# Will this change to a Trainium2 kernel pass its check?

The kernel runs 3 model parts in a row (gpt2xl, stablelm, starcoder3) on the 8 cores of one Trainium2 chip. It is written with Tile and Bass and kept as a source tree under src/, which a build step joins into one file. The check builds it, runs it in the instruction-level simulator with the race detector on, and compares the outputs with a reference. The source before the change passes.

## The change

~~~diff
--- a/src/gpt2xl/plan.py
+++ b/src/gpt2xl/plan.py
@@ -38,22 +38,22 @@
         Item("prob", WIDE, BF16, "qkv1", "att1", bufs=4),
         Item("rec", OWN_HEADS, F32, "qkv1", "att1", bufs=4),
         Item("mix_rows", OWN_HEADS * HD, BF16, "qkv1", "att1", bufs=4),
-        Item("ln2_m", 2, F32, "proj0", "proj1", bufs=2),
-        Item("ln2_bn", 12, F32, "proj0", "proj1", bufs=2),
-        Item("ln2", 4, F32, "proj0", "proj1", bufs=2),
-        Item("ln2_newton", 4, F32, "proj0", "proj1", bufs=2),
-        Item("ln2_rows", 2 * COL, BF16, "proj0", "proj1"),
-        Item("ln2_temp", MAIN_KT * 32, F32, "proj0", "proj1"),
-        Item("ln2_tail_temp", PARTS, F32, "proj0", "proj1"),
+        Item("ln2_m", 2, F32, "proj0", "down0", bufs=2),
+        Item("ln2_bn", 12, F32, "proj0", "down0", bufs=2),
+        Item("ln2", 4, F32, "proj0", "down0", bufs=2),
+        Item("ln2_newton", 4, F32, "proj0", "down0", bufs=2),
+        Item("ln2_rows", 2 * COL, BF16, "proj0", "down0"),
+        Item("ln2_temp", MAIN_KT * 32, F32, "proj0", "down0"),
+        Item("ln2_tail_temp", PARTS, F32, "proj0", "down0"),
     ]
     out += [Item(f"w_up{b}", 4 * UP, BF16, "qkv0", "up1b") for b in range(3)]
     out += [Item(f"w_down{i}", 2 * D, BF16, "qkv0", "down1b") for i in range(3)]
     return out + [Item(f"{n}{h}", T, BF16, "ln1", "att1") for n in "qk" for h in range(OWN_HEADS)]
-LIVES = (("qkv1", "proj0", "att1", "up0", "down0", "up1"), ("att1", "proj1", "proj1", "up1", "down1b", "out3"))
+LIVES = (("qkv1", "proj0", "att1", "up0", "down0", "up1"), ("att1", "proj1", "down0", "up1", "down1b", "out3"))
 def of_chunk(c, att, proj, norm, up, down, end):
     n = c.n
     last_up = "up1b" if c.index else up
-    x1_from, h2_from = ("down0", "down0") if c.index else (proj, norm)
+    x1_from, h2_from = ("up0", "up0") if c.index else (proj, norm)
     rows = [
         ("avg", PARTS, F32, "ln1", norm), ("xg_own", c.width, BF16, "ln1", proj), ("x1", c.width, F32, x1_from, end),
         ("hT", KT * c.tokens, BF16, "ln1", "qkv0" if c.index == 0 else "qkv1"),
--- a/src/phases.py
+++ b/src/phases.py
@@ -1,5 +1,5 @@
 ORDER = (
-    "ln1", "qkv0", "qkv1", "proj0", "att1", "up0", "down0", "proj1", "up1", "gate2", "down2", "up1b", "down1a", "down1b",
+    "ln1", "qkv0", "qkv1", "proj0", "att1", "up0", "proj1", "down0", "up1", "gate2", "down2", "up1b", "down1a", "down1b",
     "qkv3", "att3", "out3", "end",
 )
 INDEX = {name: i for i, name in enumerate(ORDER)}
--- a/src/schedule.py
+++ b/src/schedule.py
@@ -1,4 +1,4 @@
-from src.common.exchange import EXCHANGE, PULL, exchange
+from src.common.exchange import EXCHANGE, PULL
 from src.common.types import PARTS
 from src.common.weave import Lock, Mark, Until, Urgent, interleave, locked, pause, urgent
 from src.gpt2xl import attend, load, mlp, qkv
@@ -16,7 +16,8 @@
 from src.starcoder3 import load as load3
 from src.starcoder3 import out as out3
 from src.starcoder3 import qkv as qkv3
-from src.starcoder3.attend import Attend as Attend3, warm as attend3_tables
+from src.starcoder3.attend import Attend as Attend3
+from src.starcoder3.attend import warm as attend3_tables
 from src.starcoder3.cache import Cache
 from src.starcoder3.norm import Norm as Norm3
 FIRST, SECOND = CHUNKS
@@ -102,6 +103,7 @@
         yield Until("swap1")
         self.mlp[0].prepare()
         yield from s("up0", self.mlp[0].up())
+        yield Until("proj1")
         yield from s("down0", self.mlp[0].down())
         self.finish = [Finish(k, c, o) for c, o in zip(CHUNKS, self.own)]
         yield from locked(self.finish[0].pull, self.mlp[0].part, range(4))
@@ -115,8 +117,6 @@
         self.cache.load_keys(1)
         k.stream.issue(*self.w3.in_loads())
         self.w2.pad()
-        self.mlp2 = Mlp2(k, self.w2, self.stable)
-        self.mlp2.prepare()
         yield from s("gate2", self.mlp2.gate_up())
         yield Mark("gate2")
         yield from s("down2", self.mlp2.down())
@@ -150,15 +150,11 @@
         with k.nc.named_scope("turn3"):
             qkv3.turn(k, new, small.rows3, self.pad, self.cache.keys)
         attend3 = Attend3(k, self.pad, self.cache, new)
-        share, store = out3.Share(k, attend3.own), out3.Store(k)
-        steps = s("att3", attend3.run())
-        yield next(steps)
-        yield next(steps)
+        share, store = out3.Share(k, attend3.own, finish.store(range(2))), out3.Store(k)
+        yield Lock(True)
+        share.exchange.open()
+        yield from s("att3", attend3.run())
         finish.add(range(2))
-        yield from locked(exchange, k, finish.store(range(2)), True)
-        yield Lock(True)
-        share.exchange.open()
-        yield from steps
         share.exchange.send()
         yield Lock(False)
         yield Lock(True)
@@ -197,6 +193,8 @@
         yield Mark("proj1")
         yield from urgent(s("ln2_1", self.norm2[1].run(self.own[1].x1, small.groups, side=True)))
         yield from pause(1.5 * EXCHANGE)
+        self.mlp2 = Mlp2(k, self.w2, self.stable)
+        self.mlp2.prepare()
         self.mlp[1].prepare()
         yield from s("up1", self.mlp[1].up())
         yield Until("down2")
--- a/src/stablelm/plan.py
+++ b/src/stablelm/plan.py
@@ -6,14 +6,14 @@
         Item("avg2_a", PARTS, F32, "ln1", "up1"),
         Item("avg2_b", PARTS, F32, "ln1", "up1"),
         Item("x2", COL, BF16, "ln1", "down1b"),
-        Item("n2_rows", PREV_COL, BF16, "proj1", "up1"),
-        Item("n2_temp", 12 * OWN, F32, "proj1", "up1"),
-        Item("h2s_own", MAIN_KT * OWN, BF16, "proj1", "gate2"),
-        Item("h2s_tail", 4 * OWN, BF16, "proj1", "gate2"),
-        Item("h2s_dup16", OWN, BF16, "proj1", "gate2"),
-        Item("h2s_dup48", OWN, BF16, "proj1", "gate2"),
-        Item("h2s", CORES * MAIN_KT * OWN, BF16, "proj1", "gate2"),
-        Item("h2s_mixed", CORES * OWN, BF16, "proj1", "gate2"),
+        Item("n2_rows", PREV_COL, BF16, "up1", "up1"),
+        Item("n2_temp", 12 * OWN, F32, "up1", "up1"),
+        Item("h2s_own", MAIN_KT * OWN, BF16, "up1", "gate2"),
+        Item("h2s_tail", 4 * OWN, BF16, "up1", "gate2"),
+        Item("h2s_dup16", OWN, BF16, "up1", "gate2"),
+        Item("h2s_dup48", OWN, BF16, "up1", "gate2"),
+        Item("h2s", CORES * MAIN_KT * OWN, BF16, "up1", "gate2"),
+        Item("h2s_mixed", CORES * OWN, BF16, "up1", "gate2"),
         Item("w_in2_dup", 3 * 2 * HID, BF16, "up0", "gate2"),
         Item("w_in2_mixed", 2 * HID, BF16, "up0", "gate2"),
         Item("tanh2", T, F32, "gate2", "gate2", bufs=2),
@@ -25,5 +25,5 @@
     ]
     out += [Item(f"w_in2_{b}", 4 * 2 * HID, BF16, "att1", "gate2") for b in range(3)]
     out += [Item(f"w_down2_{i}", 3 * D, BF16, "up0", "down2") for i in range(2)]
-    return out + [Item("n2_" + n, s, F32, "proj1", "up1") for n, s in (("bn", 12), ("a", 2), ("b", 2), ("stats", 4), ("stats_newton", 4))]
+    return out + [Item("n2_" + n, s, F32, "up1", "up1") for n, s in (("bn", 12), ("a", 2), ("b", 2), ("stats", 4), ("stats_newton", 4))]
 
--- a/src/starcoder3/out.py
+++ b/src/starcoder3/out.py
@@ -15,9 +15,9 @@
         for c in range(4):
             queue.dma_start(self.x[c * SLOT : c * SLOT + B, :], wide[:, ds(k.rank * QC + c * OUT_COL, OUT_COL)])
 class Share:
-    def __init__(self, k, own):
+    def __init__(self, k, own, behind):
         self.every = k.arena.tile("mix3_every", [PARTS, CORES, HEADS, SEQS], BF16)
-        self.exchange = Exchange(k, [gather(self.every[:].rearrange("p r h b -> p r (h b)"), own[:].rearrange("p h b -> p (h b)"), "R p f -> S p R f")])
+        self.exchange = Exchange(k, [gather(self.every[:].rearrange("p r h b -> p r (h b)"), own[:].rearrange("p h b -> p (h b)"), "R p f -> S p R f")], behind=behind)
 class Store:
     def __init__(self, k):
         self.k = k
--- a/src/starcoder3/plan.py
+++ b/src/starcoder3/plan.py
@@ -14,20 +14,20 @@
         Item("k_raw", TILES * PARTS, BF16, "up1", "down1b", bufs=2),
         Item("k_t", PAIRS * (PAST + 4), BF16, "down2", "att3"),
         Item("v3", PAIRS * TILES * PARTS, BF16, "down2", "att3"),
-        Item("n3_rows", PREV // 4, BF16, "up1b", "down1b"),
-        Item("n3_temp", 16 * ODD, F32, "up1b", "down1b"),
-        Item("h3_own", KT * ODD, BF16, "up1b", "qkv3"),
-        Item("h3_every", CORES * KT * ODD, BF16, "up1b", "qkv3"),
-        Item("h3", KT * SLOT, BF16, "up1b", "qkv3"),
-        Item("qkv_own", IN_COL, BF16, "down1b", "att3"),
-        Item("q_rows", CORES * QC, BF16, "down1b", "att3"),
-        Item("k_rows", CORES * KC, BF16, "down1b", "att3"),
-        Item("v_new", SEQS * CORES * KC, BF16, "down1b", "att3"),
-        Item("q_t", (HEADS + KV) * 4, BF16, "down1b", "att3"),
+        Item("n3_rows", PREV // 4, BF16, "down1b", "down1b"),
+        Item("n3_temp", 16 * ODD, F32, "down1b", "down1b"),
+        Item("h3_own", KT * ODD, BF16, "down1b", "qkv3"),
+        Item("h3_every", CORES * KT * ODD, BF16, "down1b", "qkv3"),
+        Item("h3", KT * SLOT, BF16, "down1b", "qkv3"),
+        Item("qkv_own", IN_COL, BF16, "qkv3", "att3"),
+        Item("q_rows", CORES * QC, BF16, "qkv3", "att3"),
+        Item("k_rows", CORES * KC, BF16, "qkv3", "att3"),
+        Item("v_new", SEQS * CORES * KC, BF16, "qkv3", "att3"),
+        Item("q_t", (HEADS + KV) * 4, BF16, "qkv3", "att3"),
         Item("q_pad", PAIRS * SLOT, BF16, "ln1", "att3"),
         Item("p3", TILES * PARTS + 4, BF16, "att3", "att3", bufs=2),
         Item("pt3", (TILES + 1) * PARTS, BF16, "att3", "att3", bufs=2),
-        Item("warm3", 2, F32, "up1b", "qkv3"),
+        Item("warm3", 2, F32, "down1b", "qkv3"),
         Item("high3", 3, F32, "att3", "att3", bufs=2),
         Item("low3", 4, F32, "att3", "att3", bufs=2),
         Item("sums3", 8, F32, "att3", "att3", bufs=2),
@@ -38,5 +38,5 @@
         Item("x3", OUT_COL, BF16, "ln1", "out3"),
         Item("y2_own", OUT_COL, BF16, "out3", "end"),
         Item("y2", CORES * QC, BF16, "out3", "end"),
-    ] + [Item("n3_" + n, s, F32, "up1b", "down1b") for n, s in (("bn", 12), ("m", 2), ("stats", 4), ("stats_newton", 4))]
+    ] + [Item("n3_" + n, s, F32, "down1b", "down1b") for n, s in (("bn", 12), ("m", 2), ("stats", 4), ("stats_newton", 4))]
 
~~~

## Review

The change alters lifetimes in plan files, the phase order and the schedule. Which tracks, marks and waits do lines 81 to 160 of src/schedule.py hold, and where does the third model's exchange stand before the change?

~~~text
$ cat -n src/schedule.py | sed -n '81,160p'
81	        yield Urgent(True)
82	        yield from s("max0", attend.Maxima(k, heads).run(FIRST))
83	        swap = self.swap[0].exchange(side=False, more=self.shared.moves())
84	        yield Lock(True)
85	        swap.open()
86	        yield from s("mix0", attend.Mix(k, FIRST, heads, self.swap[0].sources()).run())
87	        self.wait_swap0 = swap.send()
88	        yield Lock(False)
89	        k.stream.issue(*self.wo.loads()[2:], *(o.load() for o in self.own), *self.small.later_loads(), after=self.wait_swap0)
90	        yield Urgent(False)
91	        yield Mark("swap0")
92	        yield from pause(EXCHANGE)
93	        yield from s("own0", self.shared.attend(FIRST, self.swap[0].shared[HD:PARTS, :]))
94	        yield Urgent(True)
95	        yield from s("proj0", project(k, FIRST, self.wo, self.swap[0], self.own[0]))
96	        self.small.flip()
97	        self.small.rows3.rotation()
98	        yield from urgent(s("ln2_0", self.norm2[0].run(self.own[0].x1, small.groups, side=False)))
99	        self.mlp = [mlp.Mlp(k, c, self.w, n, self.small.later) for c, n in zip(CHUNKS, self.norm2)]
100	        yield Mark("norm0")
101	        yield from pause(EXCHANGE)
102	        yield Until("swap1")
103	        self.mlp[0].prepare()
104	        yield from s("up0", self.mlp[0].up())
105	        yield from s("down0", self.mlp[0].down())
106	        self.finish = [Finish(k, c, o) for c, o in zip(CHUNKS, self.own)]
107	        yield from locked(self.finish[0].pull, self.mlp[0].part, range(4))
108	        yield from pause(PULL)
109	        yield Urgent(True)
110	        self.finish[0].add(range(4))
111	        yield from s("norm2", self.stable.run(self.finish[0].y, small, self.finish[0].store(range(4))))
112	        yield Urgent(False)
113	        self.w3, self.cache = load3.Weights(k), Cache(k)
114	        self.cache.load_keys(0, after=self.stable.wait)
115	        self.cache.load_keys(1)
116	        k.stream.issue(*self.w3.in_loads())
117	        self.w2.pad()
118	        self.mlp2 = Mlp2(k, self.w2, self.stable)
119	        self.mlp2.prepare()
120	        yield from s("gate2", self.mlp2.gate_up())
121	        yield Mark("gate2")
122	        yield from s("down2", self.mlp2.down())
123	        self.finish[0].write(k.nc.sync, range(4))
124	        self.finish2.residual(self.finish[0].every[0])
125	        yield from self.last()
126	    def last(self):
127	        k, s, small = self.k, self.scoped, self.small
128	        finish, part = self.finish[1], self.mlp[1].part
129	        yield from locked(self.finish2.pull, self.mlp2.part)
130	        yield Mark("down2")
131	        yield from pause(PULL)
132	        yield Urgent(True)
133	        self.finish2.add()
134	        yield from s("norm3", self.norm3.run(self.finish2.y, small, self.finish2.store()))
135	        self.norm3.pick()
136	        projection = qkv3.Projection(k)
137	        new = qkv3.NewRows(k, projection.own)
138	        yield Lock(True)
139	        new.exchange.open()
140	        yield from s("qkv3", projection.run(self.w3, self.norm3.h, small.rows3))
141	        new.exchange.send()
142	        yield Lock(False)
143	        attend3_tables(k)
144	        yield Until("down1")
145	        yield from locked(finish.pull, part, range(2), True)
146	        yield from pause(0.5 * EXCHANGE)
147	        self.residual3.load(self.finish2.every)
148	        self.finish2.write(k.nc.sync)
149	        yield Until("keys")
150	        with k.nc.named_scope("turn3"):
151	            qkv3.turn(k, new, small.rows3, self.pad, self.cache.keys)
152	        attend3 = Attend3(k, self.pad, self.cache, new)
153	        share, store = out3.Share(k, attend3.own), out3.Store(k)
154	        steps = s("att3", attend3.run())
155	        yield next(steps)
156	        yield next(steps)
157	        finish.add(range(2))
158	        yield from locked(exchange, k, finish.store(range(2)), True)
159	        yield Lock(True)
160	        share.exchange.open()
~~~

The lines from 81 to 160 did not show the side track. Which tracks hold the marks swap1 and proj1, and how are they joined, in lines 161 to 240?

~~~text
$ cat -n src/schedule.py | sed -n '161,240p'
161	        yield from steps
162	        share.exchange.send()
163	        yield Lock(False)
164	        yield Lock(True)
165	        store.exchange.open()
166	        with k.nc.named_scope("out3"):
167	            out3.project(k, share.every, self.w3, small.rows3, self.residual3.x, store.y)
168	        store.exchange.send()
169	        yield Lock(False)
170	        finish.write(k.nc.sync, range(2))
171	        store.write(k.nc.scalar)
172	    def second(self):
173	        k, s, small, heads, att = self.k, self.scoped, self.small, self.heads, self.att
174	        hT, vec = self.norm1.hT, self.small.first
175	        self.prepare()
176	        yield from pause(EXCHANGE)
177	        self.norm1.order()
178	        yield from s("qkv1", qkv.project_qk(k, SECOND, att, hT[1], heads, vec))
179	        yield Until("swap0")
180	        k.stream.issue(*self.w.up_loads(), *self.w.down_loads())
181	        yield from s("max1", attend.Maxima(k, heads).run(SECOND))
182	        yield from s("qkv1", qkv.project_v(k, SECOND, att.v, hT[1], heads, small.value_bias))
183	        yield Until("norm0")
184	        self.w.scale_bias()
185	        self.w2 = load2.Weights(k)
186	        k.stream.issue(*self.w2.in_loads()[:3], after=self.norm2[0].wait)
187	        yield from s("mix1", attend.Mix(k, SECOND, heads, self.swap[1].sources()).run())
188	        yield Lock(True)
189	        wait = self.swap[1].exchange(side=True).open().send()
190	        yield Lock(False)
191	        k.stream.issue(*self.w2.in_loads()[3:], *self.w2.down_loads(), after=wait)
192	        yield Mark("swap1")
193	        yield from pause(1.6 * EXCHANGE)
194	        yield Urgent(True)
195	        yield Until("own1")
196	        yield from s("proj1", project(k, SECOND, self.wo, self.swap[1], self.own[1]))
197	        yield Mark("proj1")
198	        yield from urgent(s("ln2_1", self.norm2[1].run(self.own[1].x1, small.groups, side=True)))
199	        yield from pause(1.5 * EXCHANGE)
200	        self.mlp[1].prepare()
201	        yield from s("up1", self.mlp[1].up())
202	        yield Until("down2")
203	        yield from s("down1", self.mlp[1].down(scalar_only=True))
204	        yield Mark("down1")
205	    def beside(self):
206	        k, s = self.k, self.scoped
207	        yield Urgent(True)
208	        yield Until("swap0")
209	        yield from pause(1.5 * EXCHANGE)
210	        yield from s("own1", self.shared.attend(SECOND, self.swap[1].shared[HD:PARTS, :]))
211	        yield Mark("own1")
212	        yield Until("gate2")
213	        k.stream.issue(self.cache.value_load(), *self.w3.o_loads())
214	        yield from s("keys", self.cache.turn_and_load(range(6)))
215	        yield Mark("keys")
216	def run(k):
217	    p = Program(k)
218	    p.start()
219	    interleave(p.chain(), p.second(), p.beside())
~~~

Lines 172 to 219 show the mark proj1 at line 197, swap1 at 192 and three tracks joined at 219; the mark down2 stood at 130 in the listing before; gate2 at 120 gets its Mlp2 from another track after the change. How does interleave order tracks, pauses and locks?

~~~text
$ cat -n src/common/weave.py | sed -n '1,80p'
1	CLOCK = 1.95
2	def pe(columns, count=1):
3	    return count * max(columns / CLOCK, 30)
4	class Mark:
5	    def __init__(self, name):
6	        self.name = name
7	class Until(Mark):
8	    pass
9	class Urgent:
10	    def __init__(self, flag):
11	        self.flag = flag
12	class Lock:
13	    def __init__(self, flag):
14	        self.flag = flag
15	def locked(function, *args):
16	    yield Lock(True)
17	    function(*args)
18	    yield Lock(False)
19	def urgent(stage):
20	    yield Urgent(True)
21	    yield from stage
22	    yield Urgent(False)
23	def run(*stages):
24	    for stage in stages:
25	        for _ in stage:
26	            pass
27	def chain(*stages):
28	    for stage in stages:
29	        yield from stage
30	def pause(wait):
31	    yield 0, wait
32	def call(function, *args):
33	    function(*args)
34	    yield 0, 0
35	def turn(thread, marks, lock):
36	    while True:
37	        if thread["wants"]:
38	            if lock and lock[0] is not thread:
39	                return None
40	            lock[:] = [thread]
41	            thread["wants"] = False
42	        step = next(thread["stage"], None)
43	        if step is None:
44	            thread["done"] = True
45	            return None
46	        if isinstance(step, Until):
47	            if step.name not in marks:
48	                thread["until"] = step.name
49	                return None
50	        elif isinstance(step, Mark):
51	            marks.add(step.name)
52	        elif isinstance(step, Urgent):
53	            thread["urgent"] = step.flag
54	        elif isinstance(step, Lock):
55	            thread["wants"] = step.flag
56	            if not step.flag:
57	                assert lock[0] is thread
58	                lock.clear()
59	        else:
60	            return step
61	def interleave(*threads):
62	    now, marks, lock = 0, set(), []
63	    state = [dict(stage=t, ready=0, until=None, urgent=False, done=False, wants=False) for t in threads]
64	    while state:
65	        free = [s for s in state if (s["until"] is None or s["until"] in marks) and not (s["wants"] and lock)]
66	        assert free, [s["until"] for s in state]
67	        ready = [s for s in free if s["ready"] <= now]
68	        if not ready:
69	            now = min(s["ready"] for s in free)
70	            continue
71	        pick = next((s for s in ready if s["urgent"]), ready[0])
72	        pick["until"] = None
73	        step = turn(pick, marks, lock)
74	        if pick["done"]:
75	            state.remove(pick)
76	        elif step:
77	            now += step[0]
78	            pick["ready"] = now + step[1]
79	    return now
~~~

The schedule lines showed Share opening its exchange before the attention steps in the changed order, with finish.store given as behind. How does Exchange treat behind, open and send, and which semaphores does it use?

~~~text
$ cat -n src/common/exchange.py | sed -n '1,80p'
1	from src.common.types import ALU, CORES
2	GROUPS = [list(range(CORES))]
3	EXCHANGE = 9000
4	PULL = 12000
5	class Move:
6	    def __init__(self, form, out, src, pattern, **sizes):
7	        self.form, self.out, self.src, self.pattern = form, out, src, pattern
8	        self.sizes = dict(sizes)
9	        if form != "repeat":
10	            self.sizes["S"] = CORES
11	    def issue(self, cc, sem, local=None):
12	        kind = {self.form: self.pattern}
13	        if self.form == "reduce":
14	            kind["op"] = ALU.add
15	        return cc.remote_dma_broadcast_einops(self.out, self.src, remote_sem=sem, local_sem=local, sizes=self.sizes or None, **kind)
16	def gather(out, src, pattern, **sizes):
17	    return Move("repeat", out, src, pattern, **sizes)
18	def scatter(out, src, pattern, **sizes):
19	    return Move("rearrange", out, src, pattern, **sizes)
20	def reduce(out, src, pattern, **sizes):
21	    return Move("reduce", out, src, pattern, **sizes)
22	class Exchange:
23	    def __init__(self, k, moves, side=False, behind=()):
24	        self.k, self.groups = k, [g for g in (moves, behind) if g]
25	        outs = [m.out for m in (*moves, *behind)]
26	        self.block = k.tc.collective(replica_groups=GROUPS, shared_outs=outs, sems=len(self.groups), stream="side" if side else None)
27	    def open(self):
28	        self.cc = self.block.__enter__()
29	        return self
30	    def send(self):
31	        totals = [sum(m.issue(self.cc, sem) for m in group) for group, sem in zip(self.groups, self.cc.sems)]
32	        waits = [
33	            self.cc.wait_inc(sem, total, acquire=[m.out for m in group])
34	            for group, sem, total in zip(self.groups, self.cc.sems, totals)
35	        ]
36	        self.block.__exit__(None, None, None)
37	        return waits[0]
38	def exchange(k, moves, side=False):
39	    return Exchange(k, moves, side).open().send()
40	def pull(k, moves, side=False):
41	    outs, sources = [m.out for m in moves], [m.src for m in moves]
42	    with k.tc.collective(replica_groups=GROUPS, shared_outs=outs, shared_ins=sources, sems=1 if side else 2, stream="side" if side else None) as cc:
43	        served = cc.sems[0]
44	        done = None if side else cc.sems[1]
45	        total = sum(m.issue(cc, served, local=done) for m in moves)
46	        if side:
47	            return cc.wait_inc(served, total, acquire=outs, acquire_for_writing=sources)
48	        mine = cc.wait_inc(done, k.nc.gpsimd.remote_dma_broadcast_local_sem_inc * len(moves), acquire=outs, block_collective=True)
49	        cc.wait_inc(served, total, acquire_for_writing=sources)
50	    return mine
~~~

The exchange lines show that behind joins the same collective as a second group with its own semaphore, sent after the first. The exchange and weave lines do not show where lifetimes are enforced. How does the Arena behind k.arena place the items, in src/common/arena.py?

~~~text
$ cat -n src/common/arena.py | sed -n '1,80p'
1	from src.common.types import BANK, BF16, F32, PARTS, size_of
2	from src.phases import INDEX
3	LIMIT = 207 * 1024
4	class Item:
5	    def __init__(self, name, elements, dtype, first, last, bufs=1):
6	        self.name, self.bufs = name, bufs
7	        self.each = (elements * size_of(dtype) + 31) // 32 * 32
8	        self.nbytes = self.each * bufs
9	        self.first, self.last = INDEX[first], INDEX[last]
10	def meet(a, b):
11	    return a.first <= b.last and b.first <= a.last
12	def first_fit(items):
13	    offsets, done, height = {}, [], 0
14	    for it in items:
15	        at = 0
16	        for other in sorted((o for o in done if meet(o, it)), key=lambda o: offsets[o.name]):
17	            if at + it.nbytes <= offsets[other.name]:
18	                break
19	            at = max(at, offsets[other.name] + other.nbytes)
20	        offsets[it.name] = at
21	        height = max(height, at + it.nbytes)
22	        done.append(it)
23	    return height, offsets
24	def place(items):
25	    tries = []
26	    for weight in (0, 1, 2, 4, 8, 16, 64):
27	        order = sorted(items, key=lambda i: (-(i.last - i.first + weight) * i.nbytes, i.name))
28	        tries.append(first_fit(order))
29	        order = sorted(items, key=lambda i: (-(i.last - i.first + 1) // (weight + 1), -i.nbytes, i.name))
30	        tries.append(first_fit(order))
31	    height, offsets = min(tries, key=lambda t: t[0])
32	    assert height <= LIMIT, f"the plan needs {height} bytes a partition"
33	    return offsets
34	class Arena:
35	    def __init__(self, tc, stack, items):
36	        self.items = {i.name: i for i in items}
37	        assert len(self.items) == len(items)
38	        self.offsets = place(items)
39	        self.pool = stack.enter_context(tc.sbuf_pool(name="arena", bufs=1))
40	        self.psum = stack.enter_context(tc.psum_pool(name="psum", bufs=2))
41	    def tile(self, name, shape, dtype):
42	        item, elements = self.items[name], 1
43	        for d in shape[1:]:
44	            elements *= d
45	        used = (elements * size_of(dtype) + 31) // 32 * 32
46	        assert used == item.each or (used < item.each and item.bufs == 1), (name, shape)
47	        return self.pool.tile(list(shape), dtype, name=name, tag=name, bufs=item.bufs, offset=self.offsets[name])
48	    def acc(self):
49	        return self.psum.tile([PARTS, BANK // 4], F32, name="acc", tag="acc", bufs=6)
50	    def flip(self, dtype=BF16):
51	        return self.psum.tile([PARTS, BANK // size_of(dtype)], dtype, name="flip" + str(size_of(dtype)), tag="flip", bufs=2)
~~~

src/common/arena.py places tiles by phase and passes fixed offsets to one pool. The earlier lines did not show the MLP code that uses hidden and part. Which banks and tiles do up and down take in src/gpt2xl/mlp.py?

~~~text
$ cat -n src/gpt2xl/mlp.py | sed -n '1,80p'
1	from src.common.matmul import product
2	from src.common.types import ACT, BF16, CORES, PARTS
3	from src.gpt2xl.config import COL, D, MAIN_KT, UP_TILES
4	class Mlp:
5	    def __init__(self, k, chunk, w, norm, vec):
6	        self.k, self.chunk, self.w, self.norm, self.vec = k, chunk, w, norm, vec
7	        self.hidden = k.arena.tile(chunk.name("hidden"), [PARTS, len(UP_TILES), chunk.tokens], BF16)
8	        self.part = k.arena.tile(chunk.name("part"), [PARTS, chunk.turns, D], BF16)
9	    def prepare(self):
10	        last = UP_TILES[6]
11	        self.k.nc.vector.memset(self.hidden[:, 6, :], 0.0)
12	        self.k.nc.vector.memset(self.hidden[last : last + 1, 6, :], 1.0)
13	    def up(self):
14	        k, nc, n = self.k, self.k.nc, self.chunk.tokens
15	        order = dict(r=CORES, t=self.chunk.turns)
16	        for m, size in enumerate(UP_TILES):
17	            ps = k.arena.acc()
18	            cols = slice(m * PARTS, m * PARTS + size)
19	            yield from product(k, ps[:size, :n], [(self.w.up_rows(kt)[:, cols], self.norm.moving(kt)) for kt in range(MAIN_KT + 1)])
20	            out = self.hidden[:size, m, :].rearrange("p (t r q) -> p r q t", **order)
21	            source = ps[:size, :n].rearrange("p (r q t) -> p r q t", **order)
22	            nc.scalar.activation(out, source, ACT.Gelu_apprx_tanh, bias=self.vec.col("b_up", m, slice(0, size)))
23	    def down(self, scalar_only=False):
24	        k, nc = self.k, self.k.nc
25	        for t in range(self.chunk.turns):
26	            for i, a in enumerate(range(0, D, COL)):
27	                ps = k.arena.acc()
28	                rows = range(len(UP_TILES))
29	                yield from product(k, ps[:, 0:COL], [(self.hidden[:, m, t * PARTS : (t + 1) * PARTS], self.w.down_rows(m)[:, a : a + COL]) for m in rows], 7)
30	                copy = nc.scalar.copy if scalar_only or i % 2 else nc.vector.tensor_copy
31	                copy(self.part[:, t, a : a + COL], ps[:, 0:COL])
~~~

The schedule showed that Mlp2 is created and prepared in another track after the change. Which tiles does its constructor and prepare claim, and what do they read of the norm, in src/stablelm/mlp.py?

~~~text
$ cat -n src/stablelm/mlp.py | sed -n '1,80p'
1	from src.common.matmul import product
2	from src.common.types import ACT, ALU, BF16, CORES, F32, PARTS, WIDE
3	from src.common.weave import pe
4	from src.stablelm.config import D, HALF, HID, MAIN_KT, T, TILES, TURNS
5	class Mlp:
6	    def __init__(self, k, w, norm):
7	        self.k, self.w, self.norm = k, w, norm
8	        self.hidden = k.arena.tile("hidden2", [PARTS, TILES + 1, TURNS, PARTS], BF16)
9	        self.part = k.arena.tile("part2", [PARTS, TURNS, D], BF16)
10	    def prepare(self):
11	        self.k.nc.gpsimd.memset(self.hidden[:], 0.0)
12	    def gated(self, m, gate, up, rows, shift):
13	        k, nc = self.k, self.k.nc
14	        t = k.arena.tile("tanh2", [PARTS, T], F32)
15	        s = k.arena.tile("silu2", [PARTS, T], F32)
16	        nc.scalar.activation(t[rows, :], gate, ACT.Tanh, scale=0.5)
17	        nc.vector.scalar_tensor_tensor(s[shift, :], t[rows, :], 1.0, gate, op0=ALU.add, op1=ALU.mult)
18	        by_turn = lambda ap, t: ap.rearrange("p (r q t) -> p t r q", r=CORES, t=TURNS)[:, t]
19	        for t in range(TURNS):
20	            out = self.hidden[rows, m, t, :].rearrange("p (r q) -> p r q", r=CORES)[:, :, 0 : T // CORES // TURNS]
21	            nc.vector.scalar_tensor_tensor(out, by_turn(s[shift, :], t), 0.5, by_turn(up, t), op0=ALU.mult, op1=ALU.mult)
22	    def gate_up(self):
23	        k, nc = self.k, self.k.nc
24	        kts = range(MAIN_KT + 1)
25	        for m in range(TILES):
26	            ps = k.arena.acc()
27	            cols = slice(m * PARTS, (m + 1) * PARTS)
28	            for i in range(2):
29	                yield from product(k, ps[:, i * T : (i + 1) * T], [(self.w.rows(kt, i, cols), self.norm.moving(kt)) for kt in kts], 8)
30	            every = slice(0, PARTS)
31	            self.gated(m, ps[:, 0:T], ps[:, T : 2 * T], every, every)
32	        ps = k.arena.acc()
33	        low, high, cols = slice(0, HALF), slice(HALF, PARTS), slice(TILES * PARTS, HID)
34	        for kt in kts:
35	            for i, rows in enumerate((low, high)):
36	                nc.tensor.matmul(ps[rows, 0:T], self.w.rows(kt, i, cols), self.norm.moving(kt), start=kt == 0, stop=kt == MAIN_KT)
37	        yield 1.2 * pe(T, MAIN_KT + 1), 0
38	        self.gated(TILES, ps[low, 0:T], ps[high, 0:T], low, high)
39	    def down(self):
40	        k, nc = self.k, self.k.nc
41	        for t in range(TURNS):
42	            for i, a in enumerate(range(0, D, WIDE)):
43	                ps = k.arena.acc()
44	                rows = range(TILES + 1)
45	                yield from product(k, ps[:], [(self.hidden[:, m, t, :], self.w.down[m // 3][:, m % 3, a : a + WIDE]) for m in rows], 6)
46	                copy = nc.scalar.copy if i % 2 else nc.vector.tensor_copy
47	                copy(self.part[:, t, a : a + WIDE], ps[:])
~~~

The change delays the n3 and h3 tiles to down1b. When does the norm of the third model create and use them, in src/starcoder3/norm.py?

~~~text
$ cat -n src/starcoder3/norm.py | sed -n '1,80p'
1	from src.common.exchange import EXCHANGE, Exchange, gather
2	from src.common.groups import averager, combine, moments, scale_shift
3	from src.common.norms import normalize
4	from src.common.types import BF16, CORES, F32, PARTS
5	from src.common.weave import Lock, pe
6	from src.starcoder3.config import B, BLOCKS, COL, D, EPS, KT, ODD, OWN, SLOT
7	class Norm:
8	    def __init__(self, k):
9	        self.k, tile = k, k.arena.tile
10	        self.own = tile("h3_own", [PARTS, KT, ODD], BF16)
11	        self.every = tile("h3_every", [PARTS, CORES, KT, ODD], BF16)
12	        self.h = tile("h3", [PARTS, KT, SLOT], BF16)
13	    def prepare(self):
14	        self.avg = averager(self.k, "avg3", SLOT, COL / D, double=slice(0, 2 * SLOT))
15	    def run(self, y1, small, behind):
16	        k, tile = self.k, self.k.arena.tile
17	        m = tile("n3_m", [PARTS, 2], F32)
18	        moments(k, m, [y1[:]], "n3_bn")
19	        share = self.exchange(behind)
20	        yield Lock(True)
21	        share.open()
22	        yield 0, 1200
23	        stats = combine(k, [(self.avg, m)], EPS, "n3_stats")
24	        rows = tile("n3_rows", [PARTS, COL], BF16)
25	        normalize(k, rows[:], y1[:], stats[:, 0:1], stats[:, 3:4])
26	        yield 100, 3000
27	        self.flip(rows, small)
28	        yield pe(PARTS, 4), 0
29	        self.wait = share.send()
30	        yield Lock(False)
31	        yield 0, 2000 + EXCHANGE
32	    def flip(self, rows, small):
33	        k, nc = self.k, self.k.nc
34	        ps = k.arena.flip()
35	        for b in range(BLOCKS):
36	            nc.tensor.transpose(ps[:, b * PARTS : (b + 1) * PARTS], rows[:, b * PARTS : (b + 1) * PARTS], k.consts.ident[:])
37	        view = ps[:, 0 : BLOCKS * PARTS].rearrange("p (k j) -> p k j", j=SLOT)[:, :, 1:OWN:2]
38	        temp = k.arena.tile("n3_temp", [PARTS, 16, ODD], F32)
39	        scale_shift(k, self.own[:, 0:16, :], view, small.groups3.main("g_a"), small.groups3.main("b_a"), temp[:])
40	        for g in range(2):
41	            cols = [small.later.cols(key, BLOCKS, first=BLOCKS * g) for key in ("g_a_dup", "b_a_dup")]
42	            temp = k.arena.tile("n3_temp", [PARTS, 16, ODD], F32)
43	            scale_shift(k, self.own[:, 16 + 4 * g : 20 + 4 * g, :], view[:, g : 16 : 4, :], *cols, temp[:, 0:BLOCKS, :])
44	    def exchange(self, behind):
45	        return Exchange(self.k, [gather(self.every[:].rearrange("p r k n -> p r (k n)"), self.own[:].rearrange("p k n -> p (k n)"), "R p f -> S p R f")], behind=behind)
46	    def pick(self):
47	        self.k.nc.vector.memset(self.h[:, :, B:SLOT], 0.0)
48	        self.k.nc.vector.tensor_copy(self.h[:, :, 0:B].rearrange("p k (r n) -> p r k n", r=2), self.every[:, 0:2])
~~~

The scheduling of down0 rests on product, imported from src/common/matmul.py in the lines of src/gpt2xl/mlp.py. What does product yield between its matmuls, a zero wait or a pause?

~~~text
$ cat -n src/common/matmul.py | sed -n '1,30p'
1	from src.common.weave import pe
2	def product(k, ps, operands, grain=4):
3	    end = len(operands) - 1
4	    for i, (stationary, moving) in enumerate(operands):
5	        k.nc.tensor.matmul(ps, stationary, moving, start=i == 0, stop=i == end)
6	        if i % grain == grain - 1 or i == end:
7	            yield pe(moving.free_size(), i % grain + 1), 0
~~~

product yields zero waits, but the split of chunks was not shown. What are the starts, ends and turns of the two chunks in src/gpt2xl/config.py?

~~~text
$ cat -n src/gpt2xl/config.py | sed -n '1,42p'
1	from src.common.types import ALL, CORES, PARTS
2	T, D, FF = 768, 1600, 6400
3	HEADS, HD = 25, 64
4	EPS = 1e-05
5	SCALE = 0.125
6	KT = 13
7	LAST = D - (KT - 1) * PARTS
8	OWN_HEADS = 3
9	OWN_COLS = OWN_HEADS * HD
10	SHARED = CORES * OWN_COLS
11	UP = FF // CORES
12	UP_TILES = [PARTS] * (UP // PARTS) + [UP % PARTS]
13	COL = 400
14	BLOCKS = 3
15	TAIL = COL - BLOCKS * PARTS
16	MAIN_KT = 4 * BLOCKS
17	SHARDS = {
18	    "gpt2xl_w_up": (None, ALL),
19	    "gpt2xl_b_up": (ALL,),
20	    "gpt2xl_w_down": (ALL, None),
21	}
22	class Chunk:
23	    def __init__(self, index, start, end, ranges):
24	        self.index, self.start, self.end, self.ranges = index, start, end, ranges
25	        self.tokens = end - start
26	        self.n = self.tokens // CORES
27	        self.tiles = range(start // PARTS, end // PARTS)
28	        self.groups = PARTS // self.n
29	        self.width = D // self.groups
30	        self.pieces = self.width // COL
31	        self.turns = self.n * CORES // PARTS
32	    def name(self, text):
33	        return f"{text}{self.index}"
34	CHUNKS = (
35	    Chunk(0, 0, 256, ((0, 0, 24), (24, 192, 8))),
36	    Chunk(1, 256, 768, ((0, 256, 64),)),
37	)
~~~

Chunk 0 holds 256 tokens in 2 turns and chunk 1 holds 512 in 4. In the change, k_raw ends at down1b, while qkv_own and q_rows now begin at qkv3. Which k_raw reads does turn_and_load emit, in src/starcoder3/cache.py?

~~~text
$ cat -n src/starcoder3/cache.py | sed -n '1,40p'
1	from src.common.stream import Load
2	from src.common.types import BF16, PARTS
3	from src.common.weave import pe
4	from src.starcoder3.config import KV, PAIRS, PAST, TILES
5	PER_BANK = 8
6	class Cache:
7	    def __init__(self, k):
8	        self.k, self.raw = k, {}
9	        self.keys = k.arena.tile("k_t", [PARTS, PAIRS, PAST + 4], BF16)
10	        self.values = k.arena.tile("v3", [PARTS, PAIRS, TILES, PARTS], BF16)
11	    def _source(self, name, pair):
12	        return self.k.ins["starcoder3_" + name][pair // KV, pair % KV].rearrange("(p t) e -> p t e", t=TILES)
13	    def load_keys(self, pair, after=None):
14	        self.raw[pair] = raw = self.k.arena.tile("k_raw", [PARTS, TILES, PARTS], BF16)
15	        self.k.stream.issue(Load([raw], [(raw[:], self._source("k_past", pair))]), after=after)
16	    def value_load(self):
17	        return Load([self.values], [(self.values[:, pair], self._source("v_past", pair)) for pair in range(PAIRS)])
18	    def flip(self, pair):
19	        k, nc, raw = self.k, self.k.nc, self.raw[pair]
20	        for a in range(0, TILES, PER_BANK):
21	            n = min(PER_BANK, TILES - a)
22	            ps = k.arena.flip()
23	            for i in range(n):
24	                nc.tensor.transpose(ps[:, i * PARTS : (i + 1) * PARTS], raw[:, a + i, :], k.consts.ident[:])
25	            copy = nc.vector.tensor_copy if a else nc.scalar.copy
26	            copy(self.keys[:, pair, a * PARTS : (a + n) * PARTS], ps[:, 0 : n * PARTS])
27	            yield pe(PARTS, n), 900
28	    def turn_and_load(self, pairs):
29	        for pair in pairs:
30	            yield from self.flip(pair)
31	            if pair + 2 < PAIRS:
32	                self.load_keys(pair + 2)
33	            yield 0, 3000
~~~

The key loop reads k_raw for six pairs with waits between. An open hazard is whether down1 and the key turns are fully emitted before qkv_own and q_rows are claimed; the length of gate2 and down2 was not shown. What are D, T, HID and TURNS in src/stablelm/config.py?

~~~text
$ cat -n src/stablelm/config.py | sed -n '1,40p'
1	from src.common.types import ALL, CORES, PARTS
2	T, D, FF = 192, 2048, 5632
3	PREV = 1600
4	REPEAT = D - PREV
5	EPS = 1e-06
6	OWN = T // CORES
7	SLOT = 32
8	HID = FF // CORES
9	TILES = HID // PARTS
10	HALF = HID - TILES * PARTS
11	TURNS = 2
12	TURN = OWN // TURNS
13	COL = D // 4
14	BLOCKS, PREV_COL, TAIL = 3, 400, 16
15	MAIN_KT = 15
16	SPLIT = REPEAT - PREV_COL
17	SHARDS = {
18	    "stablelm_w_gate": (None, ALL),
19	    "stablelm_w_up": (None, ALL),
20	    "stablelm_w_down": (ALL, None),
21	}
~~~

Byte placement stays uncomputed. Does the changed kernel pass?

## Verdict

1. The change puts proj1 before down0, alters lifetimes, prepares Mlp2 earlier and sends the chunk-1 store behind Share. Arena places tiles by phase at fixed offsets, so for tiles that share bytes the emission order is to be held against src/phases.py.
2. hidden2 and Mlp2: product yields zero waits and interleave picks the chain first among ready tracks when none is urgent, so second likely reaches Mlp2 after down0, in the pull's 12000 pause, before gate2. Closed.
3. n3 from down1b: about 3.4 us of up1 remain at gate2; they fit in the pause after down2. Closed.
4. qkv_own and q_rows from qkv3 weigh most. Stepping interleave puts the last down1 product and last k_raw flip about 42.2 us after gate2, before qkv3 opens. The margin is about 1 us. Closed, narrowly.
5. Share: finish.add precedes send, and the store has its own semaphore with a wait acquiring its output. Likely safe.
6. Memory height and exact offsets were not computed: open, but likely within the limit.

Forecast: passes.

## The check

~~~text
tile_stack_gpt2xl_stablelm_starcoder3.py: 41 modules, 2065 lines
Relative error of output 0 in the simulator: 4.060e-03
Relative error of output 1 in the simulator: 5.714e-03
Relative error of output 2 in the simulator: 6.261e-03
1 passed
~~~

## What the pass rests on

Without the wait, the chain would likely reach line 119 before second had set mlp2, an AttributeError that says nothing of memory. So the wait likely also keeps the chain behind second. With the wait placed after down0, so that mlp2 can still likely be ready at gate2, does the lost order of down0 after proj1 fail?

Until("proj1") ahead of down0 guards the new order in src/phases.py: the plan ends the wo tiles at proj1 and begins part0 at down0, so they may share bytes. With the wait behind down0, the chain likely emits copies into part0 before project has read the wo tiles for chunk 1. The first write of part0 then needs reads that stand behind it. Tile should find a cycle, if the bytes are shared.

~~~diff
--- a/src/schedule.py
+++ b/src/schedule.py
@@ -103,8 +103,8 @@
         yield Until("swap1")
         self.mlp[0].prepare()
         yield from s("up0", self.mlp[0].up())
+        yield from s("down0", self.mlp[0].down())
         yield Until("proj1")
-        yield from s("down0", self.mlp[0].down())
         self.finish = [Finish(k, c, o) for c, o in zip(CHUNKS, self.own)]
         yield from locked(self.finish[0].pull, self.mlp[0].part, range(4))
         yield from pause(PULL)
~~~

Likely a deadlock at the build: Tile's scheduler should report instructions or tile slots waiting on each other, likely around part0 and the tiles that end at proj1; the eight cores should not run.

~~~text
tile_stack_gpt2xl_stablelm_starcoder3.py: 41 modules, 2065 lines
E   concourse.bass_interp.DeadlockException: Deadlock detected!
E   Tile part0_1330 (needed by I-1830, InstTensorCopy from src/gpt2xl/mlp.py:31) is waiting for a slot of tag 'part0' (without tag= or offset=, a tile's tag is its name) of pool 'arena' (bufs=1); live tiles on the bytes of that tag's free slots: wo_pair1_361, wo_third_362.
E   Tile acc_1881 (needed by I-1882, InstMatmult from src/common/matmul.py:5) is waiting for a slot of tag 'acc' (without tag= or offset=, a tile's tag is its name) of pool 'psum' (bufs=6); all of that tag's slots are held by acc_1821, acc_1831, acc_1841, acc_1851, acc_1861, acc_1871.
E   If the tiles on a line above must be live at the same time, raise bufs= for their tag or give some of them another tag.
E   If tiles on the same bytes must be live at the same time, give one of them other bytes, for example with offset= or a larger ring window.
Core 0 deadlocked waiting for tile slot part0_1330 (space=SB, bytes=819200, tag=Some("part0_arena_95")) in I-1830
Core 0 deadlocked waiting for tile slot part0_1330 (space=SB, bytes=819200, tag=Some("part0_arena_95")) in I-1840
Core 0 deadlocked waiting for tile slot acc_1881 (space=PSUM, bytes=262144, tag=Some("acc_psum_98")) in I-1882
(cores stuck: [0]; every core's waits and its program are in check.log)
1 failed
~~~

## Why

The change puts proj1 ahead of down0 in src/phases.py, and src/common/arena.py gives bytes to tiles by phase. Until("proj1") in src/schedule.py makes the chain emit down0 after project of chunk 1. When that wait was moved behind down0, the build stopped in Tile's scheduler: part0, needed by a copy at src/gpt2xl/mlp.py:31, waited for a slot while wo_pair1 and wo_third were live on its bytes, and a matmul waited with all six acc slots held. The runs do not isolate the other moved lifetimes, the earlier Mlp2 or the store joined to Share.

In these runs, under a plan that lays part0 on bytes of wo tiles, the build held with project of chunk 1 emitted before down0 and deadlocked with the wait for it moved behind down0.

Read before the verdict: src/schedule.py:81-160, src/schedule.py:161-240, src/common/weave.py:1-80, src/common/exchange.py:1-80, src/common/arena.py:1-80, src/gpt2xl/mlp.py:1-80, src/stablelm/mlp.py:1-80, src/starcoder3/norm.py:1-80, src/common/matmul.py:1-30, src/gpt2xl/config.py:1-42, src/starcoder3/cache.py:1-40, src/stablelm/config.py:1-40.
